# Will this change to a Trainium2 kernel pass its check?

The kernel runs 3 model parts in a row (aimv2, helium, llama1b) on the 8 cores of one Trainium2 chip. It is written with Tile and Bass and kept as a source tree under src/, which a build step joins into one file. The check builds it, runs it in the instruction-level simulator with the race detector on, and compares the outputs with a reference. The source before the change passes.

## The change

~~~diff
--- a/src/common/arena.py
+++ b/src/common/arena.py
@@ -25,7 +25,7 @@
 HELIUM = SimpleNamespace(
     norm=(1, 0), raw=((6, 7), (6, 7), (4, 5)), swapped=(4, 5, 7), scores=((6, 7), (6, 7), (4, 5)), weights=(0, 1), project=(2, 5), halves=(7, 6),
 )
-LLAMA1B = SimpleNamespace(chain=3, qkv=2, past=2, values=2, keys=(6, 4, 5, 2))
+LLAMA1B = SimpleNamespace(chain=3, qkv=2, past=2, values=2, keys=(6, 4, 6, 2))
 class Arena:
     def __init__(self, nc, stack):
         self.nc = nc
--- a/src/helium/loads.py
+++ b/src/helium/loads.py
@@ -12,7 +12,10 @@
     return [(raw, raw[:], k.ins[name][:, :].rearrange("(p t) c -> p t c", p=P)) for raw, name in ((b.cosn, "helium_cos"), (b.sinn, "helium_sin"))]
 def load_front(k, b, after):
     low, high = rows(k, b, 0), rows(k, b, 1)
-    k.stream.load("load_helium", [*angles(k, b), low[0], high[0], *low[1:], *high[1:]], after=after)
+    k.stream.load("load_helium", [low[0], high[0], low[1]], after=after)
+def load_rest(k, b, after):
+    low, high = rows(k, b, 0), rows(k, b, 1)
+    k.stream.load("load_helium_r", [low[2], *high[1:], *angles(k, b)], after=after)
 def load_back(k, b, after):
     src = k.ins["helium_w_o"][:, :].rearrange("(k p) c -> p k c", p=P)
     k.stream.load("load_helium_o", pieces(b.wo, b.wo[:], src, 8), after=after)
--- a/src/schedule.py
+++ b/src/schedule.py
@@ -69,20 +69,18 @@
         (queries, a, 0, 1), (scores, a, 0), (exponents, a, 2),
         (warm, 4, 2), (divide, a, 1), (weights, a, 1), (exponents, a, 3), (warm, 5, 2), (copy, a, 1, dve), (mix, a, 1), (send_mix, a, 1),
         (divide, a, 2), (weights, a, 2), (warm, 6, 1), (copy, a, 2, act), (exponents, a, 0), (mix, a, 2), (send_mix, a, 2),
-        (divide, a, 3), (weights, a, 3), (warm, 5, 2), (copy, a, 3, dve), (mix, a, 3), (send_mix, a, 3),
+        (divide, a, 3), (weights, a, 3), (warm, 5, 2), (copy, a, 3, dve), (mix, a, 3),
         (divide, a, 0), gain(dve, a.wg, range(1)), (warm, 4, 1),
-        (project, a, 1), (send_x1, a, 1), (weights, a, 0), (copy, a, 0, act), gain(dve, a.wg, range(1, 5)), (gains.turn, 4, 2), (mix, a, 0),
-        (project, a, 2), (send_x1, a, 2), gain(dve, a.wg, range(5, 8)), gain(act, a.wu, range(2)),
-        (project, a, 3), (send_x1, a, 3), (send_mix, a, 0), (h_loads.load_front, b, [a.x1s[3]]), gain(act, a.wu, range(2, 4)), (warm, 7, 1),
+        (project, a, 1), (send_x1, a, 1), (send_mix, a, 3), (weights, a, 0), (copy, a, 0, act), gain(dve, a.wg, range(1, 5)), (gains.turn, 4, 2), (mix, a, 0),
+        (project, a, 2), (send_x1, a, 2), (h_loads.load_front, b, [a.x1s[2]]), gain(dve, a.wg, range(5, 8)), gain(act, a.wu, range(4)), (warm, 7, 2),
         (sq, a, 1, dve), gain(dve, a.wu, range(4, 8)),
-        (up, a, 1, 0, range(4)), (sums, a, 1), (roots, a, 1), (up, a, 1, 0, range(4, 8)), (halve, a, 1), (activate, a, 1), (up, a, 1, 1), (multiply, a, 1), (warm, 7, 1),
-        (turn, a, 1), (down, a, 1, dve, act), (send_down, a, 1),
-        (sq, a, 2, dve), (up, a, 2, 0), (h_weights.twice, b), (sums, a, 2), (roots, a, 2), scale(dve, 0, 0, range(4)), (halve, a, 2), (activate, a, 2),
-        (up, a, 2, 1), (sq, a, 3, act), scale(dve, 0, 0, range(4, 8)), (multiply, a, 2), (h_weights.angles, b, (4, 5)), (warm, 2, 3), (turn, a, 2),
-        scale(act, 1, 0, range(4)), scale(dve, 0, 1, range(8)), (warm, 2, 2),
-        (a_fold.run, a, 1), (a_fold.send, a, 1), (project, a, 0), scale(act, 1, 0, range(4, 8)), (down, a, 2, act, act),
-        (send_down, a, 2), (h_weights.add_up, b, 0), (up, a, 3, 0), (sums, a, 3), (roots, a, 3), scale(dve, 1, 1, range(8)),
-        (h_weights.add_up, b, 1), (halve, a, 3), (activate, a, 3), (up, a, 3, 1), (send_x1, a, 0), (multiply, a, 3), (warm, 7, 1),
+        (up, a, 1, 0, range(4)), (sums, a, 1), (roots, a, 1), (up, a, 1, 0, range(4, 8)), (halve, a, 1), (activate, a, 1), (up, a, 1, 1), (multiply, a, 1),
+        (project, a, 3), (turn, a, 1), scale(dve, 0, 0, range(4)), (down, a, 1, dve, act), (send_down, a, 1), (h_loads.load_rest, b, [a.dns[1]]),
+        (sq, a, 2, dve), (up, a, 2, 0), scale(act, 1, 0, range(5)), (sums, a, 2), (roots, a, 2), scale(dve, 0, 0, range(4, 8)), (halve, a, 2), (activate, a, 2),
+        (up, a, 2, 1), (multiply, a, 2), (turn, a, 2), scale(act, 1, 0, range(5, 8)), (h_weights.twice, b), (warm, 2, 3),
+        (a_fold.run, a, 1), (a_fold.send, a, 1), (send_x1, a, 3), (send_mix, a, 0), (h_loads.load_back, b, [a.ys[1]]),
+        (h_weights.add_up, b, 0), scale(dve, 0, 1, range(8)), (h_weights.angles, b, (4, 5)), (down, a, 2, act, act), (send_down, a, 2),
+        scale(dve, 1, 1, range(8)), (h_weights.add_up, b, 1), (warm, 7, 2),
     ]
 def helium(k, a, b, c):
     act, dve = k.act, k.dve
@@ -92,29 +90,28 @@
     swap, values, table, rotate = h_qkv.swap, h_qkv.values, h_norm.table, h_qkv.rotate
     mix = lambda t, h: [(h_att.mix, b, t, h), (h_att.send, b, t, h)]
     return [
-        (sq, a, b, 0, act), (h_loads.load_back, b, [a.zR[0]]), (l_loads.load_queries, c, [a.zR[0]]),
+        (sq, a, b, 0, act), (l_loads.load_queries, c, [a.ys[1]]),
         (products, a, b, 0, 0), (rounded, b, 0, 0), (sums, b, 0), (roots, b, 0), (products, a, b, 0, 1), (swap, b, 0, 0),
         (products, a, b, 0, 2), (rounded, b, 0, 1), (rotate, b, 0, 0), (swap, b, 0, 1), (values, b, 0), (spread, b, 0), (table, b, 0), (rotate, b, 0, 1),
-        (warm, 4, 3),
-        (scores, b, 0, 0), (scores, b, 0, 1), (exponents, b, 0, 0), (exponents, b, 0, 1), (warm, 5, 5),
-        (divide, b, 0, 0), (divide, b, 0, 1), (weights, b, 0, 0, dve), (weights, b, 0, 1, act), (warm, 5, 1), *mix(0, 0), *mix(0, 1), (fold, a, 2), (send_z, a, 2), (turn, a, 3),
-        (down, a, 3, dve, act), (a_up.squares, a, 0, act), (up, a, 0, 0), (a_up.sums, a, 0), (a_up.roots, a, 0), (a_up.halve, a, 0), (a_up.activate, a, 0),
-        (up, a, 0, 1), (send_down, a, 3), (a_up.multiply, a, 0), (a_fold.all_rows, a, 1, act, 3),
-        (h_project.run, a, b, 0), (l_loads.load_front, c, [b.mixb[0]]), (l_enter.send, b, c),
+        (a_project.run, a, 0), (a_up.squares, a, 3, act), (warm, 5, 1),
+        (scores, b, 0, 0), (scores, b, 0, 1), (exponents, b, 0, 0), (exponents, b, 0, 1), (up, a, 3, 0),
+        (divide, b, 0, 0), (divide, b, 0, 1), (weights, b, 0, 0, dve), (weights, b, 0, 1, act), (a_up.sums, a, 3), (a_up.roots, a, 3), *mix(0, 0), *mix(0, 1), (fold, a, 2), (send_z, a, 2),
+        (a_up.halve, a, 3), (a_up.activate, a, 3), (up, a, 3, 1), (a_project.send, a, 0), (a_up.multiply, a, 3), (turn, a, 3), (down, a, 3, dve, act), (send_down, a, 3),
+        (h_project.run, a, b, 0), (l_loads.load_front, c, [b.mixb[0]]), (l_enter.send, b, c), (a_fold.all_rows, a, 1, act, 3), (l_qkv.tables, c),
         (sq, a, b, 1, dve), (products, a, b, 1, 0), (rounded, b, 1, 0), (sums, b, 1), (roots, b, 1),
         (products, a, b, 1, 1), (swap, b, 1, 0), (products, a, b, 1, 2), (rounded, b, 1, 1), (rotate, b, 1, 0), (swap, b, 1, 1), (values, b, 1),
         (spread, b, 1), (table, b, 1), (rotate, b, 1, 1), (fold, a, 3), (send_z, a, 3),
-        (scores, b, 1, 0), (scores, b, 1, 1), (turn, a, 0), (l_qkv.tables, c),
+        (scores, b, 1, 0), (scores, b, 1, 1),
         (exponents, b, 1, 0), (exponents, b, 1, 1), (l_enter.turn, c), (l_enter.gain, c),
-        (l_loads.load_cache, c, "k", [0, 1], [c.xR]), (l_loads.load_cache, c, "v", [0, 1], [c.xR]), (l_loads.load_back, c, [c.xR]),
+        (l_loads.load_cache, c, "k", [0, 1], [c.xR, a.ys[3]]), (l_loads.load_cache, c, "v", [0, 1], [c.xR]), (l_loads.load_back, c, [c.xR]),
         (l_qkv.products, c, 0), (l_enter.sums, c), (l_enter.roots, c), (l_qkv.scale_tables, c), (divide, b, 1, 0), (divide, b, 1, 1),
-        (l_qkv.products, c, 1), (l_qkv.rotate, c), (weights, b, 1, 0, act), (weights, b, 1, 1, act), *mix(1, 0), *mix(1, 1), keys[0], keys[1],
+        (l_qkv.products, c, 1), (a_up.squares, a, 0, act), (l_qkv.rotate, c), (weights, b, 1, 0, act), (weights, b, 1, 1, act), (up, a, 0, 0), (a_up.sums, a, 0), *mix(1, 0), *mix(1, 1), (a_up.roots, a, 0), (a_up.halve, a, 0), (a_up.activate, a, 0), (up, a, 0, 1), (a_up.multiply, a, 0), keys[0], keys[1],
         (l_scores.spread, c), keys[2], keys[3], (sq, a, b, 2, dve), (products, a, b, 2, 0), (l_scores.scores, c), (rounded, b, 2, 0), (products, a, b, 2, 1), (sums, b, 2), (roots, b, 2), (l_scores.exponents, c),
         (swap, b, 2, 0), (products, a, b, 2, 2), (rounded, b, 2, 1), (rotate, b, 2, 0), (values, b, 2), (spread, b, 2), (swap, b, 2, 1), (table, b, 2), (l_scores.divide, c),
         (rotate, b, 2, 1),
         (h_project.send, b, 0), (outputs.store_y0, a, 1), (outputs.store_y1, b, 0), (l_mix.turn, c), (scores, b, 2, 0), (scores, b, 2, 1), (exponents, b, 2, 0), (exponents, b, 2, 1),
         (l_mix.values, c), (l_mix.lift, c), (l_mix.send, c), (divide, b, 2, 0), (weights, b, 2, 0, act), (divide, b, 2, 1), *mix(2, 0), (weights, b, 2, 1, dve), *mix(2, 1),
-        (down, a, 0, act, act), (send_down, a, 0), (a_fold.all_rows, a, 2, dve, 1),
+        (turn, a, 0), (down, a, 0, act, act), (send_down, a, 0), (a_fold.all_rows, a, 2, dve, 1),
         (h_project.run, a, b, 1), (h_project.send, b, 1), (outputs.store_y0, a, 2), (h_project.run_first, a, b, 2),
         (l_project.run, b, c), (outputs.send_y2, c), (h_project.run_second, b, 2), (h_project.run_half, b, 2, 0), (h_project.send_half, b, 0), (h_project.run_half, b, 2, 1), (h_project.send_half, b, 1),
         (fold, a, 0), (a_fold.rows, a, 0), (a_fold.send_rows, a, 0),
~~~

## Review

The diff moves load_front, adds load_rest, reorders schedule entries and changes LLAMA1B keys bank 5 to 6. This read is to find out how the arena places tiles and PSUM banks.

~~~text
$ cat -n src/common/arena.py | sed -n '1,80p'
1	from types import SimpleNamespace
2	from src.common.types import BF16, F32, P
3	SLAB = 207 * 1024
4	BANKS = 8
5	K = 1024
6	ENTRY, ENTRY_KEYS, ENTRY_END = 0, 16 * K, 24 * K
7	WEIGHTS1, WEIGHTS1_END = 24 * K, 49 * K
8	WORK1, WORK1_END = 49 * K, 88 * K
9	SOFTMAX1 = WORK1
10	HEADS1 = WORK1 + 8 * K
11	HIDDEN1, HIDDEN1_END = WORK1 + 12 * K, WORK1 + 12 * K + 7040
12	DOWN1 = WORK1_END - 11 * K
13	WEIGHTS2, WEIGHTS2_END = 88 * K, 112 * K
14	TWIN2, TWIN2_END = WEIGHTS2 + 8 * K, WEIGHTS2 + 16 * K
15	WORK2, WORK2_END = 112 * K, 132 * K
16	CONSTS, CONSTS_END = 132 * K, 136 * K
17	RECEIVE, RECEIVE_END = 136 * K, 206 * K
18	assert RECEIVE_END <= SLAB
19	AIMV2 = SimpleNamespace(
20	    rows=(0, 1, 2, 3), q=4, k=5, v=6, table=7,
21	    scores=(0, 1, 2, 3), weights=(4, 7), mix=(5, 6), project=(7, 1, 2, 3),
22	    gate=(4, 4, 6, 4), up=(5, 5, 7, 5), hidden=(0, 1), third=(4, 4, 6, 4), down=((6, 7), (2, 3), (2, 3), (2, 3)),
23	    fold=(2, 6, 2, 2), out=(2, 3, 3, 3),
24	)
25	HELIUM = SimpleNamespace(
26	    norm=(1, 0), raw=((6, 7), (6, 7), (4, 5)), swapped=(4, 5, 7), scores=((6, 7), (6, 7), (4, 5)), weights=(0, 1), project=(2, 5), halves=(7, 6),
27	)
28	LLAMA1B = SimpleNamespace(chain=3, qkv=2, past=2, values=2, keys=(6, 4, 5, 2))
29	class Arena:
30	    def __init__(self, nc, stack):
31	        self.nc = nc
32	        self.slab = stack.enter_context(nc.sbuf_tensor("slab", [P, SLAB // 2], BF16))
33	        self.base = nc.sbuf_base - SLAB
34	        self.bank = [stack.enter_context(nc.psum_tensor(f"bank{i}", [P, 512], F32)) for i in range(BANKS)]
35	        self.used = {}
36	    def place(self, name, shape, dtype, at, end=SLAB):
37	        size = 2 if dtype == BF16 else 4
38	        for n in shape[1:]:
39	            size *= n
40	        assert at % 64 == 0 and at + size <= end, (name, at, size, end)
41	        tensor = self.nc.alloc_sbuf_tensor_at(name, list(shape), dtype, offset=self.base + at)
42	        self.used[name] = (at, at + size)
43	        return tensor, -(-(at + size) // 64) * 64
44	    def lay(self, places, at, end, prefix=""):
45	        out = {}
46	        for name, (shape, dtype) in places.items():
47	            out[name], at = self.place(prefix + name, shape, dtype, at, end)
48	        return out, at
49	def wide(bank):
50	    return bank.bitcast(BF16)
~~~

This read is to find out what order the schedule had before the change and which modules its entries come from.

~~~text
$ cat -n src/schedule.py | sed -n '1,80p'
1	from contextlib import ExitStack
2	from src import outputs
3	from src.aimv2 import attention as a_att
4	from src.aimv2 import fold as a_fold
5	from src.aimv2 import loads as a_loads
6	from src.aimv2 import mlp_down as a_down
7	from src.aimv2 import mlp_up as a_up
8	from src.aimv2 import norm as a_norm
9	from src.aimv2 import plan as a_plan
10	from src.aimv2 import project as a_project
11	from src.aimv2 import qkv as a_qkv
12	from src.common import arena, consts, exchange, gains
13	from src.common.core import Core
14	from src.common.play import CUT, play
15	from src.common.warm import warm
16	from src.helium import attention as h_att
17	from src.helium import loads as h_loads
18	from src.helium import norm as h_norm
19	from src.helium import plan as h_plan
20	from src.helium import project as h_project
21	from src.helium import qkv as h_qkv
22	from src.helium import weights as h_weights
23	from src.llama1b import cache as l_cache
24	from src.llama1b import enter as l_enter
25	from src.llama1b import loads as l_loads
26	from src.llama1b import mix as l_mix
27	from src.llama1b import plan as l_plan
28	from src.llama1b import project as l_project
29	from src.llama1b import qkv as l_qkv
30	from src.llama1b import scores as l_scores
31	def run(tc, ins, outs):
32	    with ExitStack() as stack:
33	        k = Core(tc, ins, outs, stack)
34	        a = a_plan.Plan(k.arena)
35	        b = h_plan.Plan(k.arena, a.receive_end)
36	        c = l_plan.Plan(k.arena, b.work_end, b.receive_end)
37	        k.gains = gains.Gains(k.arena, k.consts.end, arena.CONSTS_END)
38	        with exchange.opened(tc, a.received + b.received + c.received, 32) as k.exchange, tc.manual_schedule():
39	            play(k, "enter", enter(k, a, b, c))
40	            play(k, "aimv2", aimv2(k, a, b, c))
41	            play(k, "helium", helium(k, a, b, c))
42	def enter(k, a, b, c):
43	    dve = k.dve
44	    turn, copy, squares = a_norm.turn, a_norm.copy, a_norm.squares
45	    return [
46	        (a_loads.load_entry, a),
47	        (consts.first,), (warm, 7, 3), CUT,
48	        (consts.rest,), (h_weights.constants, b), CUT,
49	        (a_loads.load_mlp, a), (a_loads.load_own, a), (h_project.load_own, b),
50	        (warm, 7, 6), (turn, a, 0), (copy, a, 0, dve), (squares, a, 0), (warm, 7, 1), CUT,
51	        (gains.turn, 7, 1), (warm, 7, 1), CUT,
52	        (turn, a, 1), (copy, a, 1, dve), (squares, a, 1), (turn, a, 2), (copy, a, 2, dve), (squares, a, 2), (warm, 7, 1),
53	        (turn, a, 3), (copy, a, 3, dve), (squares, a, 3), (warm, 7, 4), (a_norm.roots, a),
54	    ]
55	def aimv2(k, a, b, c):
56	    act, dve = k.act, k.dve
57	    scores, exponents, copy, mix, send_mix = a_att.scores, a_att.exponents, a_att.copy, a_att.mix, a_att.send
58	    divide, weights = a_att.divide, a_att.weights
59	    project, send_x1 = a_project.run, a_project.send
60	    gain = lambda lane, w, tiles: (a_up.gains, a, lane, w, tiles)
61	    scale = lambda lane, half, part, tiles: (h_weights.scale, b, lane, half, part, tiles)
62	    sq, up, sums, roots = a_up.squares, a_up.products, a_up.sums, a_up.roots
63	    halve, activate, multiply, turn, down, send_down = a_up.halve, a_up.activate, a_up.multiply, a_up.turn, a_down.run, a_down.send
64	    queries, keys, values = a_qkv.copy_queries, a_qkv.copy_keys, a_qkv.copy_values
65	    return [
66	        (a_qkv.gains_qk, a), (a_qkv.gains_v, a), (a_norm.diagonals, a), (a_qkv.products_qk, a),
67	        (a_qkv.products_v, a, range(6)), (queries, a, 1, 1), (keys, a), (queries, a, 2, 2),
68	        (scores, a, 1), (a_qkv.products_v, a, (6, 7)), (scores, a, 2), (scores, a, 3), (exponents, a, 1), (values, a),
69	        (queries, a, 0, 1), (scores, a, 0), (exponents, a, 2),
70	        (warm, 4, 2), (divide, a, 1), (weights, a, 1), (exponents, a, 3), (warm, 5, 2), (copy, a, 1, dve), (mix, a, 1), (send_mix, a, 1),
71	        (divide, a, 2), (weights, a, 2), (warm, 6, 1), (copy, a, 2, act), (exponents, a, 0), (mix, a, 2), (send_mix, a, 2),
72	        (divide, a, 3), (weights, a, 3), (warm, 5, 2), (copy, a, 3, dve), (mix, a, 3), (send_mix, a, 3),
73	        (divide, a, 0), gain(dve, a.wg, range(1)), (warm, 4, 1),
74	        (project, a, 1), (send_x1, a, 1), (weights, a, 0), (copy, a, 0, act), gain(dve, a.wg, range(1, 5)), (gains.turn, 4, 2), (mix, a, 0),
75	        (project, a, 2), (send_x1, a, 2), gain(dve, a.wg, range(5, 8)), gain(act, a.wu, range(2)),
76	        (project, a, 3), (send_x1, a, 3), (send_mix, a, 0), (h_loads.load_front, b, [a.x1s[3]]), gain(act, a.wu, range(2, 4)), (warm, 7, 1),
77	        (sq, a, 1, dve), gain(dve, a.wu, range(4, 8)),
78	        (up, a, 1, 0, range(4)), (sums, a, 1), (roots, a, 1), (up, a, 1, 0, range(4, 8)), (halve, a, 1), (activate, a, 1), (up, a, 1, 1), (multiply, a, 1), (warm, 7, 1),
79	        (turn, a, 1), (down, a, 1, dve, act), (send_down, a, 1),
80	        (sq, a, 2, dve), (up, a, 2, 0), (h_weights.twice, b), (sums, a, 2), (roots, a, 2), scale(dve, 0, 0, range(4)), (halve, a, 2), (activate, a, 2),
~~~

The arena keeps fixed byte regions and eight PSUM banks, and the schedule is three lists (enter, aimv2, helium), played in turn. Open hazard: banks shared by reordered stages. This read is to find out where the aimv2 tiles lie in bytes.

~~~text
$ cat -n src/aimv2/plan.py | sed -n '1,80p'
1	from src.aimv2.config import HIDDEN, KT, PARTS, STEP, TILES, TOKENS
2	from src.common import arena
3	from src.common.places import Places, per
4	from src.common.types import BF16, CORES, F32, P
5	ENTRY = {
6	    **per(TILES, "x", [P, KT * P], BF16),
7	    **per(2, "junk", [P, KT * P], BF16),
8	    "diag": ([P, 2, TILES, P], BF16),
9	    "table": ([P, TOKENS], F32),
10	}
11	TURNED = {"hT": ([P, KT, TOKENS], BF16)}
12	SQUARE = ([P, KT, P], BF16)
13	SQUARE0 = {"sq0": SQUARE}
14	SQUARES = {f"sq{t}": SQUARE for t in range(1, TILES)}
15	WEIGHTS = {
16	    **per(PARTS, "w1", [P, 2, STEP, P], BF16),
17	    "w1v": ([P, KT, P], BF16),
18	    "wo": ([P, KT, P], BF16),
19	    "wg": ([P, KT, HIDDEN], BF16),
20	    "wu": ([P, KT, HIDDEN], BF16),
21	    "wd": ([P, 3, KT * P], BF16),
22	}
23	SOFTMAX = {**per(TILES, "P", [P, TOKENS], BF16), **per(TILES, "PT", [P, TILES, P], BF16)}
24	HEADS = {
25	    "qT": ([P, TOKENS], BF16),
26	    "kT": ([P, TOKENS], BF16),
27	    "v": ([P, TILES, P], BF16),
28	}
29	ROWS = {
30	    **per(2, "tanh", [P, HIDDEN], F32),
31	    **per(2, "gate", [P, HIDDEN], F32),
32	    **per(2, "hid", [P, HIDDEN], BF16),
33	}
34	WORK = {
35	    "xs": ([P, TILES, P], BF16),
36	    **per(TILES, "mixs", [P, P], BF16),
37	    **per(TILES, "x1f", [P, P], F32),
38	    **per(TILES, "x1s", [P, P], BF16),
39	    **per(TILES, "ys", [P, P], BF16),
40	    **per(TILES, "yn", [P, P], BF16),
41	    "ssq": ([P, TILES], F32),
42	    "r": ([P, TILES], F32),
43	    "high": ([P, TILES], BF16),
44	    "low": ([P, TILES], F32),
45	    **per(TILES, "nmax", [P, 1], F32),
46	    **per(TILES, "rsum", [P, 1], F32),
47	    **per(TILES, "rinv", [P, 1], F32),
48	    **per(TILES, "mean", [P, 1], F32),
49	    **per(TILES, "rh", [P, 1], F32),
50	    **per(TILES, "c", [P, 1], F32),
51	}
52	DOWN = {**per(TILES, "dns", [P, KT, P], BF16), **per(TILES, "hidT", [P, 3, P], BF16)}
53	RECEIVE = {
54	    **per(TILES, "mixR", [P, CORES, P], BF16),
55	    **per(TILES, "x1R", [P, CORES, P], BF16),
56	    **per(TILES, "dnR", [P, CORES, P], BF16),
57	    **per(TILES - 1, "zR", [P, CORES, P], BF16),
58	    **per(TILES, "yN", [P, CORES, P], BF16),
59	}
60	class Plan(Places):
61	    def __init__(self, arena_):
62	        super().__init__(arena_, "a_")
63	        self.at = {}
64	        self.lay(ENTRY, arena.ENTRY, arena.ENTRY_KEYS)
65	        self.lay(TURNED, arena.ENTRY_KEYS, arena.ENTRY_END)
66	        self.lay(SQUARE0, arena.RECEIVE + (TILES + 1) * KT * P * 2, arena.RECEIVE_END)
67	        self.lay(SQUARES, arena.ENTRY_KEYS, arena.ENTRY_END)
68	        self.lay(WEIGHTS, arena.WEIGHTS1, arena.WEIGHTS1_END)
69	        self.lay(SOFTMAX, arena.SOFTMAX1, arena.HEADS1)
70	        self.lay(HEADS, arena.HEADS1, arena.HIDDEN1)
71	        self.lay(ROWS, arena.HIDDEN1, arena.HIDDEN1_END)
72	        self.lay(WORK, arena.HIDDEN1_END, arena.DOWN1)
73	        self.lay(DOWN, arena.DOWN1, arena.WORK1_END)
74	        self.receive_end = self.receive(RECEIVE, arena.RECEIVE, arena.RECEIVE_END)
~~~

This read is to find out how sends and receive waits are ordered in the exchange, since send_mix and send_x1 are reordered by the change.

~~~text
$ cat -n src/common/exchange.py | sed -n '1,80p'
1	from contextlib import contextmanager
2	from concourse import mybir
3	from src.common.types import CORES, EVERYONE
4	NODE = 128
5	class Exchange:
6	    def __init__(self, tc, handle):
7	        self.tc, self.cc = tc, handle
8	        self.free = list(handle.sems)
9	        self.sent, self.count, self.sources = self.free.pop(0), 0, []
10	    def broadcast(self, received, sent, **pattern):
11	        sem = self.free.pop(0)
12	        inc = self.cc.remote_dma_broadcast_einops(received, sent, remote_sem=sem, local_sem=self.sent, **pattern)
13	        self.count += self.tc.nc.gpsimd.remote_dma_broadcast_local_sem_inc
14	        self.sources.append(sent)
15	        self.cc.wait_inc(sem, inc, acquire=[received])
16	    def gather(self, received, sent, pattern, **sizes):
17	        self.broadcast(received, sent, repeat=pattern, sizes=sizes or None)
18	    def scatter(self, received, sent, pattern):
19	        self.broadcast(received, sent, rearrange=pattern)
20	    def close(self):
21	        self.cc.wait_inc(self.sent, self.count, acquire_for_writing=self.sources, block_collective=True)
22	    def store(self, pairs):
23	        for arm in self.tc.SwitchCoreId([mybir.EngineType.SP], n=NODE):
24	            if arm.logical % CORES == 0:
25	                for dst, src in pairs:
26	                    self.tc.nc.sync.dma_start(dst, src)
27	@contextmanager
28	def opened(tc, buffers, count):
29	    with tc.collective(replica_groups=EVERYONE, shared_outs=[b[:] for b in buffers], sems=count) as handle:
30	        yield Exchange(tc, handle)
~~~

This read is to find out which banks and tiles the aimv2 up stage uses for tiles 0, 1, 2 and 3.

~~~text
$ cat -n src/aimv2/mlp_up.py | sed -n '1,80p'
1	from src.aimv2.config import EPS, GAIN_M, HID, HIDDEN, KT, STAT, turn_of
2	from src.common import norms
3	from src.common.arena import AIMV2, wide
4	from src.common.types import ACT, ALU, P
5	GATE, UP, TURN = AIMV2.gate, AIMV2.up, AIMV2.hidden
6	def gains(k, p, lane, w, tiles):
7	    for i in tiles:
8	        g = k.consts.gains1[:, GAIN_M + i : GAIN_M + i + 1]
9	        if lane is k.act:
10	            n = lane.add(k.nc.scalar.activation(w[:, i, :], w[:, i, :], ACT.Copy, scale=g))
11	        else:
12	            n = lane.add(lane.engine.tensor_scalar(w[:, i, :], w[:, i, :], g, None, ALU.mult))
13	        p.at["gained", id(w), i] = n
14	    lane.over(w)
15	def squares(k, p, t, lane):
16	    p.at["squared", t] = norms.square(k, lane, p.sq[t][:], p.x1R[t][:])
17	    lane.over(p.x1R[t], p.sq[t])
18	def products(k, p, t, part, tiles=range(KT)):
19	    nc, (number, w) = k.nc, ((GATE[t], p.wg), (UP[t], p.wu))[part]
20	    bank = k.bank[number]
21	    if tiles[0] == 0:
22	        k.take(k.pe, number)
23	    for j in tiles:
24	        k.pe.wait(p.at.get(("gained", id(w), j)))
25	        inst = nc.tensor.matmul(bank[:, 0:HIDDEN], p.x1R[t][:, j, :], w[:, j, :], start=j == 0, stop=j == KT - 1)
26	    p.at["multiplied", t, part] = k.pe.add(inst)
27	    k.pe.over(p.x1R[t], w, bank)
28	def sums(k, p, t):
29	    p.at["summed", t] = norms.sums(k, TURN[turn_of(t) % 2], p.sq[t], STAT, p.at["squared", t])
30	def roots(k, p, t):
31	    p.at["rooted", t] = norms.root(k, TURN[turn_of(t) % 2], p.mean[t], p.rh[t], 4 * EPS, p.at["summed", t])
32	def halve(k, p, t):
33	    k.dve.wait(p.at["rooted", t])
34	    p.at["halved", t] = k.dve.add(k.nc.vector.scalar_tensor_tensor(p.c[t][:], p.rh[t][:], 2.0, p.rh[t][:], ALU.mult, ALU.mult))
35	    k.dve.over(p.rh[t], p.c[t])
36	def activate(k, p, t):
37	    nc, i = k.nc, turn_of(t) % 2
38	    gate = k.bank[GATE[t]]
39	    k.take(k.act, ("tanh", i))
40	    k.act.wait(p.at["multiplied", t, 0], p.at["rooted", t])
41	    n = k.act.add(nc.scalar.activation(p.tanh[i][:], gate[:, 0:HIDDEN], ACT.Tanh, scale=p.rh[t][:]))
42	    k.act.over(p.rh[t])
43	    k.take(k.dve, ("gate", i))
44	    k.dve.wait(n)
45	    n = k.dve.add(nc.vector.scalar_tensor_tensor(p.gate[i][:], p.tanh[i][:], 1.0, gate[:, 0:HIDDEN], ALU.add, ALU.mult))
46	    p.at["gated", t] = k.give(n, GATE[t], ("tanh", i))
47	    k.dve.over(gate, p.tanh[i], p.gate[i])
48	def multiply(k, p, t):
49	    nc, i = k.nc, turn_of(t) % 2
50	    up = k.bank[UP[t]]
51	    k.take(k.dve, ("hid", i))
52	    k.dve.wait(p.at["multiplied", t, 1], p.at["gated", t], p.at["halved", t])
53	    for j, (first, w) in enumerate(HID):
54	        cols = slice(first, first + w)
55	        n = k.dve.add(nc.vector.scalar_tensor_tensor(p.hid[i][:, cols], up[:, cols], p.c[t][:], p.gate[i][:, cols], ALU.mult, ALU.mult))
56	        p.at["hidden", t, j] = n
57	    k.give(n, UP[t], ("gate", i))
58	    k.dve.over(up, p.gate[i], p.c[t], p.hid[i])
59	def turn(k, p, t):
60	    nc, i = k.nc, turn_of(t) % 2
61	    for j, (first, w) in enumerate(HID):
62	        number = (TURN[i], TURN[1 - i], AIMV2.third[t])[j]
63	        out = wide(k.bank[number])[0:w, 0:P]
64	        k.take(k.pe, number)
65	        k.pe.wait(p.at["hidden", t, j])
66	        n = k.pe.add(nc.tensor.transpose(out, p.hid[i][:, first : first + w], k.consts.ident[:]))
67	        k.act.wait(n)
68	        p.at["turned", t, j] = k.give(k.act.add(nc.scalar.copy(p.hidT[t][0:w, j, :], out)), number)
69	        k.act.over(k.bank[number], p.hidT[t])
70	    k.give(n, ("hid", i))
71	    k.pe.over(p.hid[i])
~~~

This read is to find out where the llama tiles lie.

~~~text
$ cat -n src/llama1b/plan.py | sed -n '1,80p'
1	from src.common import arena
2	from src.common.places import Places, per
3	from src.common.types import BF16, CORES, F32, P
4	from src.llama1b.config import GROUP, HEAD, HEADS, KT, OUT, PAIRS, PAST, QUARTERS, ROWS, SEQS, TILES
5	CACHE = {
6	    **per(2, "kc", [P, SEQS // 2, TILES, HEAD], BF16),
7	    "keysT": ([P, PAIRS, PAST], BF16),
8	    "vc": ([P, SEQS, TILES, HEAD], BF16),
9	}
10	FRONT_A = {"wq": ([P, KT, HEADS * HEAD], BF16)}
11	FRONT_B = {"wkv": ([P, 2, KT, HEAD], BF16)}
12	BACK = {"wo": ([P, KT, OUT], BF16)}
13	EARLY = {
14	    "cosn": ([P, 32], BF16),
15	    "sinn": ([P, 32], BF16),
16	    "ownT": ([SEQS, QUARTERS, P], BF16),
17	    "mixq": ([P, QUARTERS, HEAD], BF16),
18	    "trigr": ([P, 2, 2, 32], F32),
19	}
20	TURN_A = {"turnA": ([P, HEADS + 1, HEAD], F32), "vnew": ([SEQS, HEAD], BF16)}
21	TURN_B = {"turnB": ([P, HEADS + 1, HEAD], F32), "knew": ([P, SEQS], BF16)}
22	TURNED = {"turned": ([P, HEADS + 1, HEAD], BF16)}
23	SPREAD = {
24	    "spread": ([P, PAIRS * GROUP], BF16),
25	    "trig": ([P, 2, 2, 32], F32),
26	    "vparts": ([P, HEAD], BF16),
27	}
28	TAIL = {
29	    "sq": ([P, KT, SEQS], BF16),
30	    "xg": ([P, KT, GROUP], BF16),
31	    "weights": ([P, PAST + SEQS], BF16),
32	    "weightsT": ([P, TILES, ROWS], BF16),
33	    "mixs": ([P, 2, SEQS], BF16),
34	    "ys": ([SEQS, OUT], BF16),
35	    "mean": ([P, 1], F32),
36	    "r": ([P, 1], F32),
37	    "nmax": ([P, 3], F32),
38	    "rsum": ([P, 3], F32),
39	    "rinv": ([P, 1], F32),
40	}
41	ENTER = {"xR": ([SEQS, CORES, OUT], BF16)}
42	RECEIVE = {"mixR": ([P, CORES, 2, SEQS], BF16), "yN": ([SEQS, CORES, OUT], BF16)}
43	class Plan(Places):
44	    def __init__(self, arena_, work_at, receive_at):
45	        super().__init__(arena_, "l_")
46	        self.at = {}
47	        self.lay(CACHE, arena.ENTRY, arena.ENTRY_END)
48	        self.lay(FRONT_A, arena.TWIN2, arena.TWIN2_END)
49	        self.lay(SPREAD, self.lay(FRONT_B, arena.WEIGHTS1, arena.WEIGHTS1 + 4 * arena.K), arena.WEIGHTS1 + 6 * arena.K)
50	        self.lay(BACK, arena.RECEIVE, arena.RECEIVE + 8 * arena.K)
51	        self.lay(EARLY, work_at, arena.WORK2_END)
52	        rows = arena.HIDDEN1
53	        self.lay(TURN_A, rows, rows + 1408)
54	        self.lay(TURN_B, rows + 2 * 1408, rows + 3 * 1408)
55	        self.lay(TURNED, rows + 4 * 1408, rows + 4 * 1408 + 704)
56	        self.receive(ENTER, arena.RECEIVE + 12 * arena.K, arena.RECEIVE_END)
57	        enter = self.received
58	        self.lay(TAIL, self.receive(RECEIVE, receive_at, arena.RECEIVE_END), arena.SLAB)
59	        self.received += enter
~~~

From the plans, llama enter tile xR lies at RECEIVE+12 K, over aimv2 x1R tiles, and the change moves the up stage of tile 3 into the helium list, ahead of l_enter.send. This read is to find out how l_enter.send guards that space.

~~~text
$ cat -n src/llama1b/enter.py | sed -n '1,60p'
1	from src.common import consts, norms
2	from src.common.arena import LLAMA1B, wide
3	from src.common.types import ALU, P
4	from src.llama1b.config import EPS, GAIN, KT, SEQS, STAT
5	BANK = LLAMA1B.chain
6	def send(k, b, c):
7	    k.exchange.gather(c.xR[:], b.ys[0][1 : 2 * SEQS : 2, :], "R b c -> S b R c")
8	def turn(k, c):
9	    bank = k.bank[BANK]
10	    k.take(k.pe, BANK)
11	    columns = c.xR[:].rearrange("b r c -> b (r c)").rearrange("b (p u) -> b u p", u=KT)
12	    for u in range(KT):
13	        inst = k.nc.tensor.transpose(wide(bank)[:, u * SEQS : (u + 1) * SEQS], columns[:, u, :], k.consts.ident[0:SEQS, 0:SEQS])
14	    c.at["turned"] = k.pe.add(inst)
15	    k.pe.over(c.xR)
16	def gain(k, c):
17	    bank = k.bank[BANK]
18	    x = wide(bank)[:, 0 : KT * SEQS].rearrange("p (u b) -> p u b", u=KT)
19	    columns = k.consts.gains2[:, GAIN : GAIN + KT].unsqueeze(2).to_broadcast([P, KT, SEQS])
20	    k.take(k.dve, "llama tables")
21	    k.dve.wait(c.at["turned"])
22	    gained = c.at["gained"] = k.dve.add(k.nc.vector.tensor_tensor(c.xg[:, :, 0:SEQS], x, columns, ALU.mult))
23	    k.dve.over(bank, c.xg)
24	    k.act.wait(gained)
25	    c.at["squared"] = k.give(norms.square(k, k.act, c.sq[:], x), BANK)
26	    k.act.over(bank, c.sq)
27	def sums(k, c):
28	    bank = k.bank[BANK]
29	    k.take(k.pe, BANK)
30	    k.pe.wait(c.at["squared"])
31	    squares = c.sq[:].rearrange("p j b -> p (j b)")
32	    c.at["summed"] = k.pe.add(k.nc.tensor.matmul(bank[:, 0 : KT * SEQS], k.consts.ones[:], squares, start=True, stop=True))
33	    k.pe.over(c.sq, bank)
34	def roots(k, c):
35	    bank = k.bank[BANK]
36	    own = k.consts.means[:].unsqueeze(1).to_broadcast([P, KT, SEQS])
37	    k.dve.wait(c.at["summed"])
38	    squares = bank[:, 0 : KT * SEQS].rearrange("p (j b) -> p j b", j=KT)
39	    n = k.dve.add(k.nc.vector.scalar_tensor_tensor(c.sq[:], squares, EPS / KT / consts.STAT[STAT], own, ALU.add, ALU.mult, accum_out=c.mean[:]))
40	    k.give(n, BANK)
41	    k.dve.over(bank, c.sq)
42	    k.pool.wait(n)
43	    c.at["rooted"] = k.pool.add(norms.inverse_root(k, c.r[:], c.mean[:]))
44	    k.pool.over(c.mean, c.r)
~~~

This search is to find out the llama size OUT and others, which set the width of xR.

~~~text
$ grep -rnE = src/llama1b/config.py
1:SEQS, WIDTH, HEAD, HEADS, PAST = 16, 2048, 64, 4, 512
2:KT = 16
3:TILES = PAST // 128
4:PAIRS = SEQS // 2
5:QUARTERS = 4
6:COLUMNS = (HEADS + 2) * HEAD
7:ROWS = SEQS * HEADS
8:GROUPS, GROUP = 4, 32
9:OUT = 256
10:EPS = 1e-06
11:SCALE = 0.125
12:GAIN = 16
13:STAT = 2
~~~

xR spans 8 cores times 256 times 2 bytes, 4096 bytes at RECEIVE+12 K, so in its 16 partitions it covers x1R[2] and x1R[3]. Up of tile 3, part 1, now follows the mixb[0] send. This search is to find out what a collective wait blocks.

~~~text
$ grep -rnE 'shared_outs|block_collective|def wait_inc|def remote_dma_broadcast_einops|def collective\b' lib/concourse
(library or docs, not printed)
~~~

The search points to lib/concourse/tile.py lines 607, 655, 727 and 771. This read is to find out whether the wait without block_collective holds later sends, as it is described from line 727 on.

~~~text
$ cat -n lib/concourse/tile.py | sed -n '727,806p'
(library or docs, not printed)
~~~

By lib/concourse/tile.py, wait_inc on one of the block's own semaphores, not a kept one, and without block_collective executes nothing itself; later accesses of the acquired buffers wait for the arrivals. l_enter.send accesses no dnR[3], so that wait does not order it behind the arrival of dnR[3]. This read is to find out what the banks and tiles of the helium project stage are, since its ys[0] is what l_enter.send transmits.

~~~text
$ cat -n src/helium/project.py | sed -n '1,50p'
1	from src.common import matmul
2	from src.common.arena import HELIUM
3	from src.common.types import CORES, P, ds
4	from src.helium.config import HEADS, KT, OUT
5	HALVES = HELIUM.halves
6	def load_own(k, b):
7	    k.nc.sync.dma_start(b.own[:], k.consts.ident[:, ds((k.pid % 4) * (OUT // KT), OUT // KT)])
8	def residual(k, a, b, t, out, rows):
9	    by_tile = out.rearrange("p (i j) -> p j i", j=KT)
10	    for j in range(KT):
11	        inst = k.nc.tensor.matmul(by_tile[:, j, :], a.zR[t][:, j, :], b.own[:, rows], start=j == 0, stop=False)
12	    return inst
13	def parts(b, t, h, cols):
14	    mix = (b.mixa, b.mixb)[h][t]
15	    return [(mix[:, r, :], b.wo[:, HEADS * r + h, cols]) for r in range(CORES)]
16	def run_first(k, a, b, t):
17	    k.take(k.pe, *HALVES)
18	    for j, number in enumerate(HALVES):
19	        inst = residual(k, a, b, t, k.bank[number][:, 0:P], slice(j * P // KT, (j + 1) * P // KT))
20	    k.pe.add(inst)
21	    k.pe.over(a.zR[t], b.own, *(k.bank[number] for number in HALVES))
22	def run_second(k, b, t):
23	    for j, number in enumerate(HALVES):
24	        inst = matmul.accumulate(k.nc, k.bank[number][:, 0:P], parts(b, t, 0, slice(j * P, (j + 1) * P)), start=False, stop=False)
25	    k.pe.add(inst)
26	    k.pe.over(b.mixa[t], b.wo, *(k.bank[number] for number in HALVES))
27	def run_half(k, b, t, j):
28	    number = HALVES[j]
29	    out = k.bank[number][:, 0:P]
30	    n = k.pe.add(matmul.accumulate(k.nc, out, parts(b, t, 1, slice(j * P, (j + 1) * P)), start=False))
31	    k.pe.over(b.mixb[t], b.wo, k.bank[number])
32	    k.act.wait(n)
33	    k.give(k.act.add(k.nc.scalar.copy(b.half[j][:], out)), number)
34	    k.act.over(k.bank[number], b.half[j])
35	def send_half(k, b, j):
36	    k.exchange.gather(b.halfN[j][:], b.half[j][:], "R p c -> S p R c")
37	def send(k, b, t):
38	    k.exchange.gather(b.yN[t][:], b.ys[t][:], "R p c -> S p R c")
39	def run(k, a, b, t):
40	    nc, number = k.nc, HELIUM.project[t]
41	    out = k.bank[number][:, 0:OUT]
42	    k.take(k.pe, number)
43	    residual(k, a, b, t, out, slice(0, OUT // KT))
44	    for h in range(HEADS):
45	        inst = matmul.accumulate(nc, out, parts(b, t, h, slice(0, OUT)), start=False, stop=h == HEADS - 1)
46	    n = k.pe.add(inst)
47	    k.pe.over(b.mixa[t], b.mixb[t], b.wo, a.zR[t], b.own)
48	    k.act.wait(n)
49	    b.at["projected", t] = k.give(k.act.add(nc.scalar.copy(b.ys[t][:], out)), number)
50	    k.act.over(k.bank[number], b.ys[t])
~~~

This read is to find out what the fold and send stages touch in src/aimv2/fold.py, since fold of tile 2 could acquire a later arrival before l_enter.send.

~~~text
$ cat -n src/aimv2/fold.py | sed -n '1,47p'
1	from src.aimv2.config import KT
2	from src.common import matmul
3	from src.common.arena import AIMV2, wide
4	from src.common.types import ALU, CORES, P
5	def run(k, p, t):
6	    nc, number, bank = k.nc, AIMV2.fold[t], k.bank[AIMV2.fold[t]]
7	    out = bank[:, 0:P]
8	    k.take(k.pe, number)
9	    n = k.pe.add(matmul.accumulate(nc, out, [(k.consts.ident[:], p.dnR[t][:, r, :]) for r in range(CORES)]))
10	    k.pe.over(p.dnR[t])
11	    k.dve.wait(n)
12	    p.at["folded", t] = n = k.dve.add(nc.vector.tensor_tensor(p.ys[t][:], out, p.x1f[t][:], ALU.add))
13	    k.give(n, number)
14	    k.dve.over(bank, p.x1f[t], p.ys[t])
15	def send(k, p, t):
16	    k.exchange.gather(p.zR[t - 1][:], p.ys[t][:], "R (i j) c -> S (R i) j c", j=KT)
17	def turn_rows(k, p, t, number):
18	    out = wide(k.bank[number])[:].rearrange("p (j c) -> p j c", j=KT)
19	    k.take(k.pe, number)
20	    for j in range(KT):
21	        inst = k.nc.tensor.transpose(out[:, j, :], p.zR[t - 1][:, j, :], k.consts.ident[:])
22	    p.at["rows", t] = k.pe.add(inst)
23	    k.pe.over(p.zR[t - 1], k.bank[number])
24	def copy_rows(k, p, t, lane, number):
25	    nc, bank = k.nc, k.bank[number]
26	    columns = wide(bank)[:].rearrange("p (j c) -> p c j", j=KT)
27	    out = p.yN[t][:].rearrange("p r c -> p (r c)").rearrange("p (c j) -> p c j", j=KT)
28	    lane.wait(p.at["rows", t])
29	    inst = nc.scalar.copy(out, columns) if lane is k.act else nc.vector.tensor_copy(out, columns)
30	    k.give(lane.add(inst), number)
31	    lane.over(bank, p.yN[t])
32	def all_rows(k, p, t, lane, number):
33	    turn_rows(k, p, t, number)
34	    copy_rows(k, p, t, lane, number)
35	def rows(k, p, t):
36	    nc, number, bank = k.nc, AIMV2.out[t], k.bank[AIMV2.out[t]]
37	    out = wide(bank)[:, 0:P]
38	    k.take(k.pe, number)
39	    k.pe.wait(p.at["folded", t])
40	    n = k.pe.add(nc.tensor.transpose(out, p.ys[t][:], k.consts.ident[:]))
41	    k.pe.over(p.ys[t])
42	    k.act.wait(n)
43	    k.give(k.act.add(nc.scalar.copy(p.yn[t][:], out)), number)
44	    k.act.over(bank, p.yn[t])
45	def send_rows(k, p, t):
46	    k.exchange.gather(p.yN[t][:], p.yn[t][:], "R p c -> S p R c")
~~~

Up of tile 3, part 1, on one core and the xR write of a peer stay unordered; aimv2 fold reads no x1R. This read is to find out whether helium mix takes bank 1, held from sums of tile 0 to its roots.

~~~text
$ cat -n src/helium/attention.py | sed -n '1,50p'
1	from src.common import attention
2	from src.common.arena import HELIUM
3	from src.common.types import P
4	from src.helium.config import HEADS
5	def slot(t, h):
6	    return (t * HEADS + h) % 4
7	def scores(k, b, t, h):
8	    nc, number, i, keys = k.nc, HELIUM.scores[t][h], t * HEADS + h, (t + 1) * P
9	    bank = k.bank[number]
10	    k.take(k.pe, number)
11	    k.pe.wait(b.at["rotated", t])
12	    nc.tensor.matmul(bank[:, 0:keys], b.qkT[:, h, t * P : keys], b.qkT[:, HEADS, 0:keys], start=True, stop=False)
13	    b.at["scored", i] = k.pe.add(nc.tensor.matmul(bank[:, t * P : keys], k.consts.ident[:], k.consts.causal[:], start=False, stop=True))
14	    k.pe.over(b.qkT, bank)
15	def exponents(k, b, t, h):
16	    number, i, keys = HELIUM.scores[t][h], t * HEADS + h, (t + 1) * P
17	    k.take(k.act, ("P", slot(t, h)))
18	    scale = (b.rq[t], b.at["scale", t], b.shift[i])
19	    b.at["powered", i] = attention.exponents(k, number, keys, b.nmax[i], b.P[slot(t, h)], b.rsum[i], b.at["scored", i], scale)
20	    k.act.over(b.rq[t])
21	def divide(k, b, t, h):
22	    i = t * HEADS + h
23	    b.at["divided", i] = attention.divide(k, (t + 1) * P, b.P[slot(t, h)], b.rsum[i], b.rinv[i], b.at["powered", i])
24	def weights(k, b, t, h, lane):
25	    number, i, keys, s = HELIUM.weights[h], t * HEADS + h, (t + 1) * P, slot(t, h)
26	    n = attention.turn(k, number, keys, b.P[s], b.at.get(("divided", i)))
27	    k.give(n, ("P", s))
28	    k.take(lane, ("PT", s))
29	    b.at["copied", i] = attention.copy(k, number, keys, b.PT[s], n, lane)
30	def mix(k, b, t, h):
31	    number, i, s = HELIUM.scores[t][h], t * HEADS + h, slot(t, h)
32	    bank = k.bank[number]
33	    n = attention.mix(k, number, (t + 1) * P, b.v, b.PT[s], b.at["copied", i], b.at["scaled", t])
34	    k.give(n, ("PT", s))
35	    k.act.wait(n)
36	    k.give(k.act.add(k.nc.scalar.copy((b.mixsa, b.mixsb)[h][t][:], bank[:, 0:P])), number)
37	    k.act.over(bank, (b.mixsa, b.mixsb)[h][t])
38	def send(k, b, t, h):
39	    k.exchange.gather((b.mixa, b.mixb)[h][t][:], (b.mixsa, b.mixsb)[h][t][:], "R p c -> S p R c")
~~~

src/helium/attention.py line 31 makes mix use HELIUM.scores, banks 6 and 7 for tiles 0 and 1, not banks 0 or 1, so the held sums banks do not collide with mix. Does the check report the unordered write into x1R[3]?

## Verdict

1. The change moves (up, a, 3, 1) from the aimv2 list to the helium list, behind the mixb[0] send. Its PE matmuls read x1R[3] (mlp_up.py line 25).
2. src/llama1b/plan.py line 56 puts xR at RECEIVE+12 K. Its 8*256*2 = 4096 bytes end at 16 K. In aimv2, four mixR tiles of 2 K precede x1R, so x1R[3] is at 14 K to 16 K, inside xR in the 16 partitions that xR spans.
3. Every peer's l_enter.send writes xR remotely. Its source ys[0] needs mixa[0] and mixb[0] (project.py lines 43 to 50). Before, up of tile 3 preceded the PE work of those mix tiles, so arrival of mixb[0] proved the read finished.
4. Now a core sends mixb[0] and makes its last reads of x1R[3], those of (up, a, 3, 1), only later. The later send of dnR[3] proves the read, but its wait_inc, without block_collective, executes nothing itself, and dnR[3] is read in fold of tile 3, after l_enter.send. A peer can write while a slow core still reads: unordered.
5. Helium mix of tiles 0 and 1 takes banks 6 and 7, not held banks 0 or 1.
6. Open: the full bank order in the helium list, including keys bank 6. This weighs less than step 4, so a data race is the likely result.

Forecast: data race.

## The check

~~~text
tile_stack_aimv2_helium_llama1b.py: 45 modules, 1743 lines
E   concourse.bass_interp.WorkerRaceCondition: Worker process crashed during simulation: 1 (exit code 1), 2 (exit code 1), 3 (exit code 1), 4 (exit code 1), 6 (exit code 1), 7 (exit code 1), 8 (exit code 1)
E   Worker 1 raised bass_rust.RaceCondition: Multi-core race on timed_kernel/l_xR_326: prior op issued by core 0, current op issued by core 7 (detected on core 0)
E   WRITE(timed_kernel/l_xR_326) without proper synchronization with prior op READ(timed_kernel/a_x1R3_210) which is core 0 PE instruction #414, but this WRITE is only synchronized with core 0 PE instructions through #398.
E   Prior Instruction I-1532 :  PE Matmult wait:S[pe]>=93 out=[dt.float32@bank5_set:[[512, 128], [1, 352]]] in=[dt.bfloat16@timed_kernel/a_wu_127_set+2464:[[2816, 128], [1, 352]], dt.bfloat16@timed_kernel/a_x1R3_210_set+896:[[1024, 128], [1, 128]]] start_tensor_calc=False stop_tensor_calc=True tile_size=(128, 128) tile_position=(0, 0)  update:S[pe]++1 layer=timed_kernel
E   Current Instruction I-1638 :  PL RemoteDMABroadcastHostgenTriggerAnt wait:S[collective_8_88]>=16 out=[dt.bfloat16@timed_kernel/l_xR_326_set:[[2048, 16], [1, 2048]]] in=[dt.bfloat16@timed_kernel/h_ys0_246_set+256:[[512, 16], [1, 256]]] contiguous_bytes=512 remote_sem=133 remote_sem_name=collective_16_88 local_sem_update=SyncUpdate(sync_type='semaphore', id=117, ant_name='collective_0_88', update_mode='sem-add-imm', update_value=16, update_reg=None) src_stride_d=0 src_stride_i=524288 src_stride_j=0 dst_stride_s=512 dst_stride_i=262144 dst_stride_j=0 dim_i=16 dim_j=1 dst_shared=False cce=0 cce_dtype=0 replica_group_size=8 port_peer_only=False  layer=timed_kernel
E   Prior READ AP: PhysicalAccessPattern(ap=[[1024, 128], [1, 128]], offset=896, dtype=dt.bfloat16, dynamic_ap_info=None, memref='timed_kernel/a_x1R3_210', memsetref='timed_kernel/a_x1R3_210_set', shape_register=None, bass_ap=None)
E   Current WRITE AP: PhysicalAccessPattern(ap=[[2048, 16], [1, 256]], offset=1792, dtype=dt.bfloat16, dynamic_ap_info=None, memref='timed_kernel/l_xR_326', memsetref='timed_kernel/l_xR_326_set', shape_register=None, bass_ap=None)
E   Shadow view of prior READ:683
E   Shadow view of current WRITE:921
E   Prior Instruction Traceback:
E     File "test_sim_stack_aimv2_helium_llama1b.py", line 1161, in test_tile_stack_aimv2_helium_llama1b
E       _rtest()
E     File "test_sim_stack_aimv2_helium_llama1b.py", line 867, in test_tile_stack_aimv2_helium_llama1b
E       _ret = tile_stack_aimv2_helium_llama1b_kernel(tc, ins, outs)
E     File "src/main.py:14, in tile_stack_aimv2_helium_llama1b_kernel
E       schedule__run(tc, ins, outs)
E     File "src/schedule.py:41, in schedule__run
E       common_play__play(k, "helium", schedule__helium(k, a, b, c))
E     File "src/common/play.py:17, in common_play__play
E       flush()
E     File "src/common/play.py:10, in flush
E       fn(k, *args)
E     File "src/aimv2/mlp_up.py:25, in aimv2_mlp_up__products
E       inst = nc.tensor.matmul(bank[:, 0:aimv2_config__HIDDEN], p.x1R[t][:, j, :], w[:, j, :], start=j == 0, stop=j == aimv2_config__KT - 1)
E   Current Instruction Traceback:
E     File "test_sim_stack_aimv2_helium_llama1b.py", line 1161, in test_tile_stack_aimv2_helium_llama1b
E       _rtest()
E     File "test_sim_stack_aimv2_helium_llama1b.py", line 867, in test_tile_stack_aimv2_helium_llama1b
E       _ret = tile_stack_aimv2_helium_llama1b_kernel(tc, ins, outs)
E     File "src/main.py:14, in tile_stack_aimv2_helium_llama1b_kernel
E       schedule__run(tc, ins, outs)
E     File "src/schedule.py:41, in schedule__run
E       common_play__play(k, "helium", schedule__helium(k, a, b, c))
E     File "src/common/play.py:18, in common_play__play
E       step[0](k, *step[1:])
E     File "src/llama1b/enter.py:7, in llama1b_enter__send
E       k.exchange.gather(c.xR[:], b.ys[0][1 : 2 * llama1b_config__SEQS : 2, :], "R b c -> S b R c")
E     File "src/common/exchange.py:17, in gather
E       self.broadcast(received, sent, repeat=pattern, sizes=sizes or None)
E     File "src/common/exchange.py:12, in broadcast
...
E       trigger = self.tc.nc.gpsimd.remote_dma_broadcast_einops(
E     File "concourse/bass.py", line 830, in remote_dma_broadcast_einops
E   (The other workers' errors are in this exception's `raised`, and on stderr.)
1 failed
~~~

## Finding the cause

The check reports a race: core 7 writes l_xR while core 0's PE matmul of up, tile 3, part 1 reads a_x1R3, ordered only through PE 398 against 414. This search is to find out each use of x1R and xR in src/.

~~~text
$ grep -rnE 'x1R|xR' src
src/aimv2/project.py:9:    matmul.accumulate(nc, out, [(p.wo[:, i, :], p.mixR[t][:, i, :]) for i in range(KT)], stop=False)
src/aimv2/project.py:11:    k.pe.over(p.wo, p.mixR[t], p.xs)
src/aimv2/project.py:18:    k.exchange.gather(p.x1R[t][:], p.x1s[t][:], "R p c -> S p R c")
src/aimv2/plan.py:54:    **per(TILES, "mixR", [P, CORES, P], BF16),
src/aimv2/plan.py:55:    **per(TILES, "x1R", [P, CORES, P], BF16),
src/aimv2/attention.py:31:    k.exchange.gather(p.mixR[t][:], p.mixs[t][:], "R p c -> S p R c")
src/aimv2/mlp_up.py:16:    p.at["squared", t] = norms.square(k, lane, p.sq[t][:], p.x1R[t][:])
src/aimv2/mlp_up.py:17:    lane.over(p.x1R[t], p.sq[t])
src/aimv2/mlp_up.py:25:        inst = nc.tensor.matmul(bank[:, 0:HIDDEN], p.x1R[t][:, j, :], w[:, j, :], start=j == 0, stop=j == KT - 1)
src/aimv2/mlp_up.py:27:    k.pe.over(p.x1R[t], w, bank)
src/outputs.py:14:    early = a.mixR + a.x1R + a.dnR + a.zR + b.mixa + b.mixb + b.yN[:1] + [c.xR, c.mixR, *c.kc, c.vc, c.wo, c.wq, c.wkv, b.wo]
src/schedule.py:106:        (l_loads.load_cache, c, "k", [0, 1], [c.xR, a.ys[3]]), (l_loads.load_cache, c, "v", [0, 1], [c.xR]), (l_loads.load_back, c, [c.xR]),
src/llama1b/mix.py:60:    k.exchange.gather(c.mixR[:], c.mixs[:], "R p h b -> S p R h b")
src/llama1b/project.py:8:    matmul.accumulate(nc, out, [(c.mixR[:, i // 2, i % 2, :], c.wo[:, i, :]) for i in range(KT)], stop=False)
src/llama1b/project.py:10:    k.pe.over(c.mixR, c.wo, b.ys[0])
src/llama1b/plan.py:41:ENTER = {"xR": ([SEQS, CORES, OUT], BF16)}
src/llama1b/plan.py:42:RECEIVE = {"mixR": ([P, CORES, 2, SEQS], BF16), "yN": ([SEQS, CORES, OUT], BF16)}
src/llama1b/enter.py:7:    k.exchange.gather(c.xR[:], b.ys[0][1 : 2 * SEQS : 2, :], "R b c -> S b R c")
src/llama1b/enter.py:11:    columns = c.xR[:].rearrange("b r c -> b (r c)").rearrange("b (p u) -> b u p", u=KT)
src/llama1b/enter.py:15:    k.pe.over(c.xR)
~~~

This read is to find out how the helium list stands in the changed file around the mix of tile 0 and up of tile 3.

~~~text
$ cat -n src/schedule.py | sed -n '84,104p'
84	    ]
85	def helium(k, a, b, c):
86	    act, dve = k.act, k.dve
87	    scores, exponents, divide, weights, keys = h_att.scores, h_att.exponents, h_att.divide, h_att.weights, l_cache.steps(k, c)
88	    up, turn, down, send_down, fold, send_z = a_up.products, a_up.turn, a_down.run, a_down.send, a_fold.run, a_fold.send
89	    sq, products, sums, roots, rounded, spread = h_norm.squares, h_qkv.products, h_norm.sums, h_norm.roots, h_qkv.rounded, h_norm.spread
90	    swap, values, table, rotate = h_qkv.swap, h_qkv.values, h_norm.table, h_qkv.rotate
91	    mix = lambda t, h: [(h_att.mix, b, t, h), (h_att.send, b, t, h)]
92	    return [
93	        (sq, a, b, 0, act), (l_loads.load_queries, c, [a.ys[1]]),
94	        (products, a, b, 0, 0), (rounded, b, 0, 0), (sums, b, 0), (roots, b, 0), (products, a, b, 0, 1), (swap, b, 0, 0),
95	        (products, a, b, 0, 2), (rounded, b, 0, 1), (rotate, b, 0, 0), (swap, b, 0, 1), (values, b, 0), (spread, b, 0), (table, b, 0), (rotate, b, 0, 1),
96	        (a_project.run, a, 0), (a_up.squares, a, 3, act), (warm, 5, 1),
97	        (scores, b, 0, 0), (scores, b, 0, 1), (exponents, b, 0, 0), (exponents, b, 0, 1), (up, a, 3, 0),
98	        (divide, b, 0, 0), (divide, b, 0, 1), (weights, b, 0, 0, dve), (weights, b, 0, 1, act), (a_up.sums, a, 3), (a_up.roots, a, 3), *mix(0, 0), *mix(0, 1), (fold, a, 2), (send_z, a, 2),
99	        (a_up.halve, a, 3), (a_up.activate, a, 3), (up, a, 3, 1), (a_project.send, a, 0), (a_up.multiply, a, 3), (turn, a, 3), (down, a, 3, dve, act), (send_down, a, 3),
100	        (h_project.run, a, b, 0), (l_loads.load_front, c, [b.mixb[0]]), (l_enter.send, b, c), (a_fold.all_rows, a, 1, act, 3), (l_qkv.tables, c),
101	        (sq, a, b, 1, dve), (products, a, b, 1, 0), (rounded, b, 1, 0), (sums, b, 1), (roots, b, 1),
102	        (products, a, b, 1, 1), (swap, b, 1, 0), (products, a, b, 1, 2), (rounded, b, 1, 1), (rotate, b, 1, 0), (swap, b, 1, 1), (values, b, 1),
103	        (spread, b, 1), (table, b, 1), (rotate, b, 1, 1), (fold, a, 3), (send_z, a, 3),
104	        (scores, b, 1, 0), (scores, b, 1, 1),
~~~

This read is to find out which banks and waits the common turn, copy and mix functions use, for moving the matmuls of bank 5 between the two mixes.

~~~text
$ cat -n src/common/attention.py | sed -n '1,50p'
1	from src.common import matmul, softmax
2	from src.common.arena import wide
3	from src.common.types import ALU, P
4	def exponents(k, number, keys, nmax, weights, total, scored, scale=None):
5	    nc, bank = k.nc, k.bank[number]
6	    k.dve.wait(scored)
7	    n = k.dve.add(softmax.negated_max(nc, nmax[:], bank[:, 0:keys]))
8	    factor, shift = 1.0, nmax
9	    if scale:
10	        factors, ready, shift = scale
11	        k.dve.wait(n, ready)
12	        n = k.dve.add(nc.vector.tensor_scalar(shift[:], nmax[:], factors[:], None, ALU.mult))
13	        k.dve.over(nmax, factors)
14	        factor = factors[:]
15	    k.act.wait(n)
16	    n = k.act.add(softmax.exponents(nc, weights[:, 0:keys], bank[:, 0:keys], shift[:], total[:], factor))
17	    k.act.over(bank, shift, weights, total)
18	    return k.give(n, number)
19	def turned(bank, keys):
20	    return wide(bank)[:, 0:keys].rearrange("p (j c) -> p j c", c=P)
21	def divide(k, keys, weights, total, inverse, powered):
22	    k.dve.wait(powered)
23	    n = softmax.divide(k, weights[:, 0:keys], total[:], inverse[:])
24	    k.dve.over(weights, total, inverse)
25	    return n
26	def turn(k, number, keys, weights, divided):
27	    bank = k.bank[number]
28	    k.take(k.pe, number)
29	    k.pe.wait(divided)
30	    n = k.pe.add(matmul.turn_blocks(k.nc, turned(bank, keys), weights, k.consts.ident, matmul.even_blocks(keys // P)))
31	    k.pe.over(weights, bank)
32	    return n
33	def copy(k, number, keys, out, ready, lane):
34	    bank = k.bank[number]
35	    lane.wait(ready)
36	    src, dst = turned(bank, keys), out[:, 0 : keys // P, :]
37	    inst = k.nc.scalar.copy(dst, src) if lane is k.act else k.nc.vector.tensor_copy(dst, src)
38	    n = k.give(lane.add(inst), number)
39	    lane.over(bank, out)
40	    return n
41	def mix(k, number, keys, values, weights, *ready):
42	    k.take(k.pe, number)
43	    k.pe.wait(*ready)
44	    pairs = [(values[:, j, :], weights[:, j, :]) for j in range(keys // P)]
45	    n = k.pe.add(matmul.accumulate(k.nc, k.bank[number][:, 0:P], pairs))
46	    k.pe.over(weights, values, k.bank[number])
47	    return n
~~~

Outside outputs.py line 14, x1R is read by squares and products in mlp_up.py. In schedule.py line 99 the second product of tile 3 stands behind the mixb[0] send of line 98, and the two helium mixes of tile 0 take banks 6 and 7, not bank 5. Does the kernel pass with that product between the two mixes?

The message names the write of l_xR from core 7 into core 0 while core 0's PE matmul of a_up.products for tile 3, with wu in bank 5, still reads a_x1R3. xR covers 12 K to 16 K of RECEIVE (llama1b/plan.py line 56), and x1R[3] lies at 14 K to 16 K. A peer sends xR once ys[0] is made from mixa[0] and mixb[0], so arrivals of mixb[0] are what releases that memory. The change's line 99 of src/schedule.py puts (up, a, 3, 1) behind the mixb[0] send of line 98, and nothing that the peer acquires before its xR send follows the read: PE is known to be past 398, and the read is 414. With the matmuls ahead of the PE work of mixb[0], that send orders them again.

~~~diff
--- a/src/schedule.py
+++ b/src/schedule.py
@@ -95,8 +95,8 @@
         (products, a, b, 0, 2), (rounded, b, 0, 1), (rotate, b, 0, 0), (swap, b, 0, 1), (values, b, 0), (spread, b, 0), (table, b, 0), (rotate, b, 0, 1),
         (a_project.run, a, 0), (a_up.squares, a, 3, act), (warm, 5, 1),
         (scores, b, 0, 0), (scores, b, 0, 1), (exponents, b, 0, 0), (exponents, b, 0, 1), (up, a, 3, 0),
-        (divide, b, 0, 0), (divide, b, 0, 1), (weights, b, 0, 0, dve), (weights, b, 0, 1, act), (a_up.sums, a, 3), (a_up.roots, a, 3), *mix(0, 0), *mix(0, 1), (fold, a, 2), (send_z, a, 2),
-        (a_up.halve, a, 3), (a_up.activate, a, 3), (up, a, 3, 1), (a_project.send, a, 0), (a_up.multiply, a, 3), (turn, a, 3), (down, a, 3, dve, act), (send_down, a, 3),
+        (divide, b, 0, 0), (divide, b, 0, 1), (weights, b, 0, 0, dve), (weights, b, 0, 1, act), (a_up.sums, a, 3), (a_up.roots, a, 3), *mix(0, 0), (up, a, 3, 1), *mix(0, 1), (fold, a, 2), (send_z, a, 2),
+        (a_up.halve, a, 3), (a_up.activate, a, 3), (a_project.send, a, 0), (a_up.multiply, a, 3), (turn, a, 3), (down, a, 3, dve, act), (send_down, a, 3),
         (h_project.run, a, b, 0), (l_loads.load_front, c, [b.mixb[0]]), (l_enter.send, b, c), (a_fold.all_rows, a, 1, act, 3), (l_qkv.tables, c),
         (sq, a, b, 1, dve), (products, a, b, 1, 0), (rounded, b, 1, 0), (sums, b, 1), (roots, b, 1),
         (products, a, b, 1, 1), (swap, b, 1, 0), (products, a, b, 1, 2), (rounded, b, 1, 1), (rotate, b, 1, 0), (swap, b, 1, 1), (values, b, 1),
~~~

The race on xR and x1R[3] is likely gone, since each core's mixb[0] send now follows its last read of x1R[3] in PE order. Bank 5 is free there, so the build likely accepts the order, and the check likely passes with matching outputs.

~~~text
tile_stack_aimv2_helium_llama1b.py: 45 modules, 1743 lines
Relative error of output 0 in the simulator: 3.684e-03
Relative error of output 1 in the simulator: 6.046e-03
Relative error of output 2 in the simulator: 7.658e-03
1 passed
~~~

## Why

By src/llama1b/plan.py xR takes 4096 bytes from RECEIVE+12 K in each of its 16 (SEQS) rows and so covers x1R[3] at 14 K to 16 K in those rows. A peer's l_enter.send writes xR from ys[0], which h_project.run makes from mixa[0] and mixb[0]. The change put (up, a, 3, 1), whose PE matmuls read x1R[3], behind the mixb[0] send, so the arrival of mixb[0] no longer showed that read done. The check raised RaceCondition: core 7's write of l_xR against core 0's PE read #414 of a_x1R3, synchronized only through #398. Moving just that entry between mix(0, 0) and mix(0, 1) made the check pass.

In these runs the race came with the last read of x1R[3] behind the mixb[0] send; the source before the change and the version that passed had it ahead of the PE work for mixb[0].

Read before the verdict: src/common/arena.py:1-80, src/schedule.py:1-80, src/aimv2/plan.py:1-80, src/common/exchange.py:1-80, src/aimv2/mlp_up.py:1-80, src/llama1b/plan.py:1-80, src/llama1b/enter.py:1-60, lib/concourse/tile.py:727-806, src/helium/project.py:1-50, src/aimv2/fold.py:1-47, src/helium/attention.py:1-50.
